# Will this change to a Trainium2 kernel pass its check?

The kernel runs 3 model parts in a row (tinystar, lstm, stablelm) on the 8 cores of one Trainium2 chip. It is written with Tile and Bass and kept as a source tree under src/, which a build step joins into one file. The check builds it, runs it in the instruction-level simulator with the race detector on, and compares the outputs with a reference. The source before the change passes.

## The change

~~~diff
--- a/src/schedule.py
+++ b/src/schedule.py
@@ -8,7 +8,7 @@
 from src.stablelm import inputs as s_inputs, load as s_load, plan as s_plan, project as s_project, qkv as s_qkv, rope, score, soft, value
 from src.stablelm.config import CHUNKS, HELD, K as K_BLOCKS, LOADS, SCORES, TURNS, VALUES
 from src.tinystar import attend, ffn, finish, load as t_load, plan as t_plan, project as t_project, qkv as t_qkv
-from src.tinystar.config import LAYERS, P, RUN
+from src.tinystar.config import LAYERS
 STAGES = ["setup"] + [f"t{i}.{s}" for i in range(LAYERS) for s in ("norm", "qkv", "attend", "proj", "up", "down")]
 STAGES += ["hand"] + [f"l{s}" for s in range(STEPS)] + ["end"]
 def all_spans():
@@ -22,7 +22,6 @@
     x_in = t_load.tokens(k)
     t_load.norms(k)
     t_load.weights(k, 0, "kv")
-    k.stream.hold(x_in[P - RUN :])
     t_load.weights(k, 0, "q")
     t_load.vectors(k)
     with k.exchange.session({f"kv{i}": k.arena.tile(f"t_kv_all{i}")[:] for i in range(LAYERS)}):
@@ -42,7 +41,6 @@
             if layer == 0:
                 for part in ("kv", "q"):
                     t_load.weights(k, 1, part)
-                s_load.weights(k)
                 l_load.input_weight(k)
             else:
                 l_load.weights(k)
@@ -53,7 +51,7 @@
             hT = t_qkv.normed(k, layer, 1)
             ffn.mlp(k, layer, hT, WARM_NORM if layer + 1 < LAYERS else 0)
             if layer == 1:
-                ahead.loads("down", None)
+                ahead.loads("down")
     return finish.rounded(k)
 def lstm(k, y0, y0T, between):
     slots = {n: flat(k.arena.tile(f"l_xT{n[1]}"), 2) for n in ("x1", "x2")}
@@ -66,23 +64,28 @@
         twice = l_start.state(k)
         l_start.own_block(k)
         between.turns("hand")
+        s_load.weights(k, "q", slots["x2"])
         states, banks = [k.arena.tile("l_state0")[:]], l_step.input_parts(k, 0)
         for s in range(STEPS):
             if s == 2:
                 l_project.step_rows(k, 1, states[2])
                 s_inputs.gather(k)
+            if s == 1:
+                s_load.weights(k, "k", states[1])
             l_step.state_part(k, s, banks, states[s])
             mine, twice = l_step.cell(k, s, banks, twice)
             states.append(l_step.spread(k, s, mine))
             between.sends(s, y0)
-            between.loads(s, slots["x3"] if s == HELD else None)
+            if s == HELD:
+                s_load.weights(k, "v", slots["x3"])
+            between.loads(s)
             if s not in (0, 2):
                 l_project.step_rows(k, s - 1, states[s])
             between.first(s)
             if s % PAIR == 1 and s + 1 < STEPS:
                 banks = l_step.input_parts(k, s + 1)
             between.then(s)
-            if s < 2:
+            if s == 0:
                 warm.products(k, WARM_EXCHANGE, 2)
         l_project.step_rows(k, STEPS - 1, states[STEPS])
         between.last()
@@ -96,9 +99,7 @@
             s_load.values(self.k, chunk - CHUNKS)
     def turn(self, chunk):
         s_load.turn(self.k, chunk, self.raw.pop(chunk))
-    def loads(self, s, arrived):
-        if arrived is not None:
-            self.k.stream.hold(arrived)
+    def loads(self, s):
         for chunk in LOADS.get(s, ()):
             self.load(chunk)
     def turns(self, s):
@@ -132,10 +133,11 @@
         self.turns(s)
         if s in SCORES:
             score.past(k, self.ps, self.qd, range(*SCORES[s]))
+        if s == 3:
+            self.p = soft.softmax(k, score.stored(k, self.ps))
         if s == 4:
-            p = soft.softmax(k, score.stored(k, self.ps))
             self.new_ps = value.new_part(k, self.qkv)
-            self.pd, self.ps = value.columns(k, p), value.start(k)
+            self.pd, self.ps = value.columns(k, self.p), value.start(k)
             self.values(s)
         if s == 5:
             s_load.out_weight(k)
--- a/src/stablelm/config.py
+++ b/src/stablelm/config.py
@@ -12,9 +12,9 @@
 CHUNK = 16
 CHUNKS = SEQS // CHUNK
 TURN = 4
-LOADS = {"down": (0, 1), 2: (2, 3, 4, 5, 6, 7), 3: (8, 9, 10, 11, 12), 4: (13, 14, 15)}
-TURNS = {"hand": (0, 1), "qkv": (2, 3, 4), 3: (5, 6), 4: (7,)}
+LOADS = {"down": (0, 1), 2: (2, 3, 4, 5, 6, 7), 3: (8, 9, 10), 4: (11, 12, 13, 14, 15)}
+TURNS = {"hand": (0, 1), "qkv": (2, 3), 3: (4, 5, 6, 7)}
 HELD = 2
-SCORES = {3: (0, 5), 4: (5, 8)}
+SCORES = {3: (0, 8)}
 VALUES = {4: (0, 4), 5: (4, 8)}
 
--- a/src/stablelm/load.py
+++ b/src/stablelm/load.py
@@ -9,10 +9,10 @@
         k.nc.sync.dma_start(out=bias[:, i * OWN_WIDTH : (i + 1) * OWN_WIDTH], in_=k.ins[f"stablelm_b_{name}"].unsqueeze(0))
     for i, name in enumerate(("cos", "sin")):
         k.nc.sync.dma_start(out=turn[:, i * ROT : (i + 1) * ROT], in_=k.ins[f"stablelm_{name}"].to_broadcast([P, ROT]))
-def weights(k):
-    tile = k.arena.tile("s_w_qkv")
-    src = lambda name: k.ins[f"stablelm_w_{name}"].rearrange("(k p) n -> p k n", p=P)
-    k.stream.load(tile, *[(tile[:, :, i * OWN_WIDTH : (i + 1) * OWN_WIDTH], src(name)) for i, name in enumerate("qkv")])
+def weights(k, name, arrived):
+    tile, at = k.arena.tile("s_w_qkv"), "qkv".index(name) * OWN_WIDTH
+    k.stream.hold(arrived)
+    k.stream.load(tile, (tile[:, :, at : at + OWN_WIDTH], k.ins[f"stablelm_w_{name}"].rearrange("(k p) n -> p k n", p=P)))
 def out_weight(k):
     tile = k.arena.tile("s_w_o")
     k.stream.load(tile, (tile[:], k.ins["stablelm_w_o"].rearrange("(k p) n -> p k n", p=P)))
--- a/src/stablelm/plan.py
+++ b/src/stablelm/plan.py
@@ -1,13 +1,13 @@
 from src.common import norm, params
 from src.common.arena import Span
 from src.common.kit import BF16, CORES, F32
-from src.stablelm.config import CHUNK, CHUNKS, HALF, HEAD, HI, K, LO, LOADS, OWN, OWN_WIDTH, P, PAST, ROT, SCORES, SEQS, TURNS
+from src.stablelm.config import CHUNK, CHUNKS, HALF, HEAD, HI, K, LO, LOADS, OWN, OWN_WIDTH, P, PAST, ROT, SEQS, TURNS
 PARAM_ROWS = 2 * K
 BANKS = {"s_params": (6,), "s_norm": (6, 7), "s_qkv": (4,), "s_qT": (6,), "s_scores": (7,), "s_soft": (4,), "s_pT": (7,), "s_new": (6,), "s_values": (4,), "s_out": (4,)}
 def spans():
     out = norm.spans("s", HALF, "l2", "l2") + params.spans("s", PARAM_ROWS, "hand", "hand", "l2")
     out += [
-        Span("s_w_qkv", [P, K, 3 * OWN_WIDTH], BF16, "t0.attend", "l2"),
+        Span("s_w_qkv", [P, K, 3 * OWN_WIDTH], BF16, "hand", "l2"),
         Span("s_w_o", [P, K, OWN_WIDTH], BF16, "l5", "l7"),
         Span("s_b_qkv", [1, 3 * OWN_WIDTH], BF16, "hand", "l2"),
         Span("s_turn", [P, 2 * ROT], BF16, "hand", "l2"),
@@ -19,11 +19,11 @@
         Span("s_q", [P, OWN_WIDTH], BF16, "l3", "l3"),
         Span("s_prod", [P, OWN_WIDTH], F32, "l3", "l3"),
         Span("s_own", [P, OWN], F32, "hand", "l4"),
-        Span("s_qd", [P, SEQS, 2, OWN], BF16, "l3", "l4"),
+        Span("s_qd", [P, SEQS, 2, OWN], BF16, "l3", "l3"),
         Span("s_new", [P, 8, OWN], F32, "l3", "l4"),
-        Span("s_sT", [P, SEQS * OWN], F32, "l4", "l4"),
-        Span("s_p", [P, LO, OWN, HI], BF16, "l4", "l4"),
-        Span("s_e", [P, OWN, LO, HI], F32, "l4", "l4"),
+        Span("s_sT", [P, SEQS * OWN], F32, "l3", "l3"),
+        Span("s_p", [P, LO, OWN, HI], BF16, "l3", "l4"),
+        Span("s_e", [P, OWN, LO, HI], F32, "l3", "l3"),
         Span("s_pd", [P, SEQS, LO, OWN], BF16, "l4", "l5"),
         Span("s_pv", [P, OWN_WIDTH], BF16, "l4", "l4"),
         Span("s_mixT", [P, 2, P], BF16, "l5", "l5"),
@@ -35,7 +35,7 @@
     stage = lambda s: {"down": "t1.down", "hand": "hand", "qkv": "l2"}.get(s, f"l{s}")
     turned = {c: stage(s) for s, chunks in TURNS.items() for c in chunks}
     come = {c: stage(s) for s, chunks in LOADS.items() for c in chunks}
-    out += [Span(f"s_k{i}", [P, CHUNK, LO * HEAD], BF16, turned[i], "l3" if i < SCORES[3][1] else "l4") for i in range(CHUNKS)]
+    out += [Span(f"s_k{i}", [P, CHUNK, LO * HEAD], BF16, turned[i], "l3") for i in range(CHUNKS)]
     out += [Span(f"s_raw{i}", [P, CHUNK, LO * HEAD], BF16, come[i], turned[i]) for i in range(CHUNKS)]
     out += [Span(f"s_v{i}", [P, CHUNK, LO * HEAD], BF16, come[CHUNKS + i], "l5") for i in range(CHUNKS)]
     return out
~~~

## Review

The change moves the loads of s_w_qkv, the softmax stage and several span lifetimes. Which files make up src, so that the stream code can be opened?

~~~text
$ wc -l src/*
    1 src/NAME
  206 src/build.py
   68 src/common/arena.py
   19 src/common/consts.py
   40 src/common/exchange.py
   21 src/common/kit.py
   32 src/common/norm.py
    8 src/common/order.py
   26 src/common/params.py
   35 src/common/stream.py
    7 src/common/transpose.py
   17 src/common/warm.py
   11 src/lstm/config.py
   20 src/lstm/load.py
   29 src/lstm/plan.py
   24 src/lstm/project.py
   37 src/lstm/start.py
   45 src/lstm/step.py
   12 src/main.py
  165 src/schedule.py
    9 src/stablelm/cache.py
   19 src/stablelm/config.py
    8 src/stablelm/inputs.py
   33 src/stablelm/load.py
   41 src/stablelm/plan.py
   15 src/stablelm/project.py
   22 src/stablelm/qkv.py
   12 src/stablelm/rope.py
   41 src/stablelm/score.py
   23 src/stablelm/soft.py
   43 src/stablelm/value.py
   37 src/tinystar/attend.py
   11 src/tinystar/config.py
   47 src/tinystar/ffn.py
   21 src/tinystar/finish.py
   20 src/tinystar/grid.py
   58 src/tinystar/load.py
   26 src/tinystar/mix.py
   41 src/tinystar/peak.py
   40 src/tinystar/plan.py
   25 src/tinystar/project.py
   45 src/tinystar/qkv.py
 1460 total
~~~

The listing gives src/common/stream.py 35 lines, and the change calls hold and load from it. What do hold and load emit, on which queue, and with what ordering?

~~~text
$ cat -n src/common/stream.py | sed -n '1,35p'
1	from src.common.arena import Span
2	from src.common.kit import BF16
3	from src.common.order import behind
4	SLOTS, SLOT_ELEMS = 16, 3072
5	DEPTH = 4
6	def spans(first, last):
7	    return [Span(f"ring{i}", [128, SLOT_ELEMS], BF16, first, last[i]) for i in range(SLOTS)]
8	def corner(ap):
9	    return ap[(slice(0, 1),) * len(ap.shape)]
10	class Stream:
11	    def __init__(self, k):
12	        self.k, self.live, self.gate, self.last = k, {}, None, None
13	        self.slots = self.loads = 0
14	        self.sems = [k.tc.alloc_semaphore(f"stream{i}") for i in range(DEPTH)]
15	    def hold(self, arrived):
16	        self.gate = arrived
17	    def load(self, tile, *parts):
18	        k, sem = self.k, self.sems[self.loads % DEPTH]
19	        if self.gate is not None:
20	            k.nc.gpsimd.tensor_copy(out=corner(tile[:]), in_=corner(self.gate))
21	            self.gate = None
22	        with k.tc.tile_critical(name=f"load{self.loads}", done={(sem, 16 * len(parts)): [tile[:]]}) as section:
23	            for out, src in parts:
24	                k.nc.sync.dma_start(out=out, in_=src).then_inc(sem, 16)
25	        if self.last is not None:
26	            behind(k, section, self.last, "stream order")
27	        self.last = section
28	        self.loads += 1
29	    def ring(self, name, shape, *parts):
30	        tile = self.k.arena.fresh(f"ring{self.slots % SLOTS}", shape, BF16)
31	        self.slots += 1
32	        self.load(tile, *[(tile[:] if cut is None else tile[:, cut], src) for cut, src in parts])
33	        self.live[name] = tile
34	    def take(self, name):
35	        return self.live.pop(name)
~~~

In src/common/stream.py lines 18 to 28, the gate of load is a gpsimd copy into the tile's corner. The listing gives src/schedule.py 165 lines, and the change edits it most. In which order does the old source emit stages and loads?

~~~text
$ cat -n src/schedule.py | sed -n '1,80p'
1	from src.common import consts, stream, warm
2	from src.common.arena import Arena
3	from src.common.exchange import Exchange
4	from src.common.order import by_hand
5	from src.common.stream import Stream
6	from src.lstm import load as l_load, plan as l_plan, project as l_project, start as l_start, step as l_step
7	from src.lstm.config import PAIR, PARTS, STEPS
8	from src.stablelm import inputs as s_inputs, load as s_load, plan as s_plan, project as s_project, qkv as s_qkv, rope, score, soft, value
9	from src.stablelm.config import CHUNKS, HELD, K as K_BLOCKS, LOADS, SCORES, TURNS, VALUES
10	from src.tinystar import attend, ffn, finish, load as t_load, plan as t_plan, project as t_project, qkv as t_qkv
11	from src.tinystar.config import LAYERS, P, RUN
12	STAGES = ["setup"] + [f"t{i}.{s}" for i in range(LAYERS) for s in ("norm", "qkv", "attend", "proj", "up", "down")]
13	STAGES += ["hand"] + [f"l{s}" for s in range(STEPS)] + ["end"]
14	def all_spans():
15	    return consts.spans("setup", "end") + warm.spans("setup", "l2") + stream.spans("setup", RING_LAST) + t_plan.spans() + l_plan.spans() + s_plan.spans()
16	RING_LAST = {i: "t1.proj" for i in range(2, 6)} | {i: "t1.up" for i in range(6, 12)} | {i: "t1.down" for i in (0, 1, 12, 13, 14, 15)}
17	WARM_NORM, WARM_EXCHANGE, WARM_INPUT = 12, 12, 24
18	def flat(tile, lead):
19	    names = " ".join("abc"[: len(tile.shape) - lead])
20	    return tile[:].rearrange(f"p r {names} -> p r ({names})") if len(tile.shape) > 3 else tile[:]
21	def tinystar(k, ahead):
22	    x_in = t_load.tokens(k)
23	    t_load.norms(k)
24	    t_load.weights(k, 0, "kv")
25	    k.stream.hold(x_in[P - RUN :])
26	    t_load.weights(k, 0, "q")
27	    t_load.vectors(k)
28	    with k.exchange.session({f"kv{i}": k.arena.tile(f"t_kv_all{i}")[:] for i in range(LAYERS)}):
29	        for layer in range(LAYERS):
30	            hT = t_qkv.normed(k, layer, 0, x_in if layer == 0 else None)
31	            if layer == 0:
32	                t_load.blanks(k)
33	            with by_hand(k, "PE"):
34	                every = t_qkv.keys_values(k, layer, hT)
35	                qz, out = t_qkv.queries(k, layer, hT)
36	                warm.products(k, WARM_EXCHANGE, 1)
37	            if layer == 0:
38	                t_load.mask(k)
39	            k.stream.hold(every)
40	            for part in ("o", "up", "down"):
41	                t_load.weights(k, layer, part)
42	            if layer == 0:
43	                for part in ("kv", "q"):
44	                    t_load.weights(k, 1, part)
45	                s_load.weights(k)
46	                l_load.input_weight(k)
47	            else:
48	                l_load.weights(k)
49	            keys, values = t_qkv.spread(k, every)
50	            mixT = attend.attend(k, qz, keys, values)
51	            out = t_project.attention_out(k, layer, mixT)
52	            warm.products(k, WARM_NORM, 0, out)
53	            hT = t_qkv.normed(k, layer, 1)
54	            ffn.mlp(k, layer, hT, WARM_NORM if layer + 1 < LAYERS else 0)
55	            if layer == 1:
56	                ahead.loads("down", None)
57	    return finish.rounded(k)
58	def lstm(k, y0, y0T, between):
59	    slots = {n: flat(k.arena.tile(f"l_xT{n[1]}"), 2) for n in ("x1", "x2")}
60	    slots |= {f"state{s}": k.arena.tile(f"l_state{s}")[:] for s in range(1, STEPS + 1)}
61	    slots |= {"x3": k.arena.tile("s_x")[:], "mixT": flat(k.arena.tile("s_mixT_all"), 2)}
62	    slots |= {"y0": finish.buffer(k), "y2": s_project.buffer(k)} | {f"y1{n}": l_project.buffer(k, n) for n in range(len(PARTS))}
63	    with k.exchange.session(slots), by_hand(k, "PE", "DVE", "ACT", "POOL"):
64	        l_start.inputs(k, y0T)
65	        warm.products(k, WARM_INPUT, 2)
66	        twice = l_start.state(k)
67	        l_start.own_block(k)
68	        between.turns("hand")
69	        states, banks = [k.arena.tile("l_state0")[:]], l_step.input_parts(k, 0)
70	        for s in range(STEPS):
71	            if s == 2:
72	                l_project.step_rows(k, 1, states[2])
73	                s_inputs.gather(k)
74	            l_step.state_part(k, s, banks, states[s])
75	            mine, twice = l_step.cell(k, s, banks, twice)
76	            states.append(l_step.spread(k, s, mine))
77	            between.sends(s, y0)
78	            between.loads(s, slots["x3"] if s == HELD else None)
79	            if s not in (0, 2):
80	                l_project.step_rows(k, s - 1, states[s])
~~~

The second half of src/schedule.py holds the class whose loads and then the change edits. Which calls stand in each step of that class?

~~~text
$ cat -n src/schedule.py | sed -n '81,160p'
81	            between.first(s)
82	            if s % PAIR == 1 and s + 1 < STEPS:
83	                banks = l_step.input_parts(k, s + 1)
84	            between.then(s)
85	            if s < 2:
86	                warm.products(k, WARM_EXCHANGE, 2)
87	        l_project.step_rows(k, STEPS - 1, states[STEPS])
88	        between.last()
89	class Between:
90	    def __init__(self, k):
91	        self.k, self.raw = k, {}
92	    def load(self, chunk):
93	        if chunk < CHUNKS:
94	            self.raw[chunk] = s_load.keys(self.k, chunk)
95	        else:
96	            s_load.values(self.k, chunk - CHUNKS)
97	    def turn(self, chunk):
98	        s_load.turn(self.k, chunk, self.raw.pop(chunk))
99	    def loads(self, s, arrived):
100	        if arrived is not None:
101	            self.k.stream.hold(arrived)
102	        for chunk in LOADS.get(s, ()):
103	            self.load(chunk)
104	    def turns(self, s):
105	        for chunk in TURNS.get(s, ()):
106	            self.turn(chunk)
107	    def sends(self, s, y0):
108	        if s == 3:
109	            finish.send(self.k, y0)
110	        if s == PARTS[0][1] + 1:
111	            l_project.send(self.k, 0)
112	        if s == PARTS[1][1] + 1:
113	            l_project.send(self.k, 1)
114	    def first(self, s):
115	        k = self.k
116	        if s == 2:
117	            warm.products(k, WARM_INPUT, 2)
118	            hT, self.ps = s_qkv.normed(k), s_qkv.start(k)
119	            s_qkv.products(k, self.ps, hT, range(K_BLOCKS))
120	        if s == 5:
121	            self.values(s)
122	            self.mixT = value.mix(k, self.ps, self.new_ps)
123	    def then(self, s):
124	        k = self.k
125	        if s == 2:
126	            self.turns("qkv")
127	            self.qkv = s_qkv.rows(k, self.ps)
128	            rope.turn(k, self.qkv)
129	        if s == 3:
130	            self.qd, self.ps = score.columns(k, self.qkv), score.start(k)
131	            score.new_key(k, self.qkv)
132	        self.turns(s)
133	        if s in SCORES:
134	            score.past(k, self.ps, self.qd, range(*SCORES[s]))
135	        if s == 4:
136	            p = soft.softmax(k, score.stored(k, self.ps))
137	            self.new_ps = value.new_part(k, self.qkv)
138	            self.pd, self.ps = value.columns(k, p), value.start(k)
139	            self.values(s)
140	        if s == 5:
141	            s_load.out_weight(k)
142	            finish.store(k)
143	        if s == 6:
144	            l_project.store(k, 0)
145	        if s == 7:
146	            s_project.output(k, self.mixT)
147	    def values(self, s):
148	        value.past(self.k, self.ps, self.pd, range(*VALUES[s]))
149	    def last(self):
150	        k = self.k
151	        l_project.send(k, 2)
152	        s_project.store(k)
153	        l_project.store(k, 1)
154	        l_project.store(k, 2)
155	def run(tc, ctx, kit):
156	    k = kit
157	    k.arena = Arena(tc, ctx, all_spans(), STAGES, t_plan.BANKS | l_plan.BANKS | s_plan.BANKS)
158	    k.stream, k.exchange, k.params = Stream(k), Exchange(k), {}
159	    k.consts = consts.Consts(k)
160	    warm.clear(k)
~~~

A new hazard shows: load line 20 writes the whole tile's corner, so gates for k and v would hit the q columns. The file src/stablelm/load.py holds weights, keys, turn and values. Which queues and engines do those use before the change?

~~~text
$ cat -n src/stablelm/load.py | sed -n '1,33p'
1	from src.common.kit import U32
2	from src.common.params import Params
3	from src.stablelm.config import CHUNK, K, LO, OWN_WIDTH, P, ROT, TURN
4	def vectors(k):
5	    rows = lambda name: k.ins[f"stablelm_{name}"].rearrange("(n p) -> n p", p=P)
6	    k.params["s"] = Params(k, "s", [(n, K, [(rows(n), 0, 0)]) for n in ("g_a", "b_a")])
7	    bias, turn = k.arena.tile("s_b_qkv"), k.arena.tile("s_turn")
8	    for i, name in enumerate("qkv"):
9	        k.nc.sync.dma_start(out=bias[:, i * OWN_WIDTH : (i + 1) * OWN_WIDTH], in_=k.ins[f"stablelm_b_{name}"].unsqueeze(0))
10	    for i, name in enumerate(("cos", "sin")):
11	        k.nc.sync.dma_start(out=turn[:, i * ROT : (i + 1) * ROT], in_=k.ins[f"stablelm_{name}"].to_broadcast([P, ROT]))
12	def weights(k):
13	    tile = k.arena.tile("s_w_qkv")
14	    src = lambda name: k.ins[f"stablelm_w_{name}"].rearrange("(k p) n -> p k n", p=P)
15	    k.stream.load(tile, *[(tile[:, :, i * OWN_WIDTH : (i + 1) * OWN_WIDTH], src(name)) for i, name in enumerate("qkv")])
16	def out_weight(k):
17	    tile = k.arena.tile("s_w_o")
18	    k.stream.load(tile, (tile[:], k.ins["stablelm_w_o"].rearrange("(k p) n -> p k n", p=P)))
19	def cache(k, name, chunk):
20	    view = k.ins[f"stablelm_{name}_past"].rearrange("b h (s l) e -> (h s) b (l e)", l=LO)
21	    return view[:, chunk * CHUNK : (chunk + 1) * CHUNK, :]
22	def keys(k, chunk):
23	    raw = k.arena.tile(f"s_raw{chunk}")
24	    k.stream.load(raw, (raw[:], cache(k, "k", chunk)))
25	    return raw
26	def turn(k, chunk, raw):
27	    out = k.arena.tile(f"s_k{chunk}")
28	    for b in range(0, CHUNK, TURN):
29	        flat = lambda t: t[:, b : b + TURN, :].rearrange("p b f -> p (b f)").bitcast(U32)
30	        k.nc.vector.transpose(out=flat(out), in_=flat(raw))
31	def values(k, chunk):
32	    tile = k.arena.tile(f"s_v{chunk}")
33	    k.stream.load(tile, (tile[:], cache(k, "v", chunk)))
~~~

The file src/stablelm/qkv.py reads s_w_qkv. Which slices of the weight tile enter the products, and does row 0, column 0 belong to q?

~~~text
$ cat -n src/stablelm/qkv.py | sed -n '1,22p'
1	from src.common import norm
2	from src.stablelm.config import EPS, HALF, K, KHALF, OWN_WIDTH, P
3	CUTS = ((0, 512), (512, 3 * OWN_WIDTH))
4	def normed(k):
5	    a, p = k.arena, k.params["s"]
6	    unit = norm.centre(k, "s", a.tile("s_x")[:].rearrange("p c f -> p (c f)"), HALF, EPS, 512)
7	    return norm.turned(k, "s", unit, a.tile("s_hT"), p.col("g_a"), p.col("b_a"), KHALF)
8	def start(k):
9	    ps, bias = k.arena.bank("s_qkv", [P, 3 * OWN_WIDTH]), k.arena.tile("s_b_qkv")
10	    for lo, hi in CUTS:
11	        k.nc.tensor.matmul(ps[:, lo:hi], lhsT=k.consts.ones[:], rhs=bias[:, lo:hi], start=True, stop=False)
12	    return ps
13	def products(k, ps, hT, blocks):
14	    w = k.arena.tile("s_w_qkv")
15	    for i in blocks:
16	        for lo, hi in CUTS:
17	            k.nc.tensor.matmul(ps[:, lo:hi], lhsT=hT[:, i, :], rhs=w[:, i, lo:hi], start=False, stop=i == K - 1)
18	def rows(k, ps):
19	    out = k.arena.tile("s_qkv")
20	    for lo, hi in CUTS:
21	        k.nc.vector.tensor_copy(out[:, lo:hi], ps[:, lo:hi])
22	    return out
~~~

Where does src/lstm/start.py gather x2, so that the POOL gate for q cannot block its own arrival?

~~~text
$ cat -n src/lstm/start.py | sed -n '1,37p'
1	import concourse.bass as bass
2	from src.common.kit import ALU, BF16, CORES
3	from src.lstm.config import G, GATES, K, P, SEQS, SKIP, SOURCE_K
4	from src.tinystar.config import BLOCK, RUN
5	def inputs(k, y0T):
6	    k.exchange.gather("x1", y0T[:, 1].rearrange("p k j -> p (k j)"), "R p f -> S p R f")
7	    k.exchange.gather("x2", y0T[:, 2:4].rearrange("p i k j -> p (i k j)"), "R p f -> S p R f")
8	def rows(k, i, first, count):
9	    a, out = k.arena, []
10	    while count:
11	        block, at = divmod(first, BLOCK)
12	        n = min(count, BLOCK - at)
13	        tile = a.tile("l_xT1")[:, :, i, :] if block == 0 else a.tile("l_xT2")[:, :, block - 1, i, :]
14	        out.append((tile[:, at // RUN : (at + n) // RUN, :], n))
15	        first, count = first + n, count - n
16	    return out
17	def own_block(k):
18	    a, mine = k.arena, bass.ds(k.nc.gpsimd.partition_id() % SOURCE_K, 1)
19	    own = a.tile("l_x_own")[:].rearrange("p (i c j) -> p i c j", c=CORES, j=RUN)
20	    k.nc.gpsimd.dma_start(out=own[:, 0], in_=a.tile("l_xT1")[:, :, mine, :].rearrange("p c k j -> p c (k j)"))
21	    for i in range(2):
22	        k.nc.gpsimd.dma_start(out=own[:, 1 + i], in_=a.tile("l_xT2")[:, :, i, mine, :].rearrange("p c k j -> p c (k j)"))
23	def state(k):
24	    a, nc = k.arena, k.nc
25	    ps = a.bank("l_start", [P, K + 2, SEQS], BF16)
26	    ident = k.consts.ident[:SEQS, :SEQS]
27	    nc.tensor.transpose(ps[:, K + 1, 0:GATES], a.tile("l_b_in")[:], k.consts.ident[:GATES, :GATES])
28	    bias = a.tile("l_bias")
29	    for g in range(GATES):
30	        nc.vector.tensor_scalar(out=bias[:, g : g + 1], in0=ps[:, K + 1, g : g + 1], scalar1=1.0 if g == G else 0.5, scalar2=None, op0=ALU.mult)
31	    for i in range(K):
32	        nc.tensor.transpose(ps[:, i, :], a.tile("l_h0")[:, i * P : (i + 1) * P], ident)
33	    nc.tensor.transpose(ps[:, K, :], a.tile("l_c0")[:], ident)
34	    nc.vector.tensor_copy(a.tile("l_state0")[:], ps[:, 0:K, :])
35	    cell = a.fresh("l_cell0")
36	    nc.vector.tensor_scalar(out=cell[:], in0=ps[:, K, :], scalar1=2.0, scalar2=None, op0=ALU.mult)
37	    return cell
~~~

Softmax moves from step 4 to step 3. Which tiles and banks do the score functions touch, so that the new spans of s_qd and s_sT can be judged?

~~~text
$ cat -n src/stablelm/score.py | sed -n '1,41p'
1	from src.common.kit import ALU, AX, BF16
2	from src.stablelm import cache
3	from src.stablelm.config import CHUNK, CHUNKS, HEAD, HI, LO, OWN, OWN_WIDTH, P, PAIR, SEQS
4	def own_heads(k):
5	    ident = k.consts.ident_f32[:].rearrange("p (h x) -> p h x", h=OWN)
6	    k.nc.vector.tensor_reduce(out=k.arena.tile("s_own")[:], in_=ident, axis=AX.X, op=ALU.add)
7	def spread(k, out, src):
8	    b, n = out.shape[1], out.shape[2]
9	    own = k.arena.tile("s_own")[:].unsqueeze(1).unsqueeze(1).to_broadcast([P, b, n, OWN])
10	    k.nc.vector.tensor_tensor(out=out, in0=src.rearrange("p n b -> p b n").unsqueeze(3).to_broadcast([P, b, n, OWN]), in1=own, op=ALU.mult)
11	def new_key(k, qkv):
12	    nc, a = k.nc, k.arena
13	    prod = a.tile("s_prod")
14	    nc.vector.tensor_tensor(out=prod[:], in0=qkv[:, 0:OWN_WIDTH], in1=qkv[:, OWN_WIDTH : 2 * OWN_WIDTH], op=ALU.mult)
15	    nc.vector.tensor_reduce(out=a.tile("s_new")[:, 0, :], in_=prod[:].rearrange("p (h e) -> p h e", e=HEAD), axis=AX.X, op=ALU.add)
16	def columns(k, qkv):
17	    nc, a = k.nc, k.arena
18	    q, qd = a.tile("s_q"), a.tile("s_qd")
19	    nc.vector.tensor_copy(q[:], qkv[:, 0:OWN_WIDTH])
20	    ps = a.bank("s_qT", [P, 2, SEQS], BF16)
21	    halves = q[:].rearrange("p (f two) -> p two f", two=2)
22	    for par in range(2):
23	        nc.tensor.transpose(ps[:, par, :], halves[:, par, :], k.consts.ident[:])
24	    spread(k, qd[:], ps[:])
25	    return qd
26	def start(k):
27	    return k.arena.bank("s_scores", [P, SEQS, OWN])
28	def past(k, ps, qd, chunks):
29	    tile = lambda chunk: k.arena.tile(f"s_k{chunk}")
30	    def products(chunk):
31	        keys = tile(chunk)[:].rearrange("p b (l two) -> p b two l", two=2)
32	        for b in range(CHUNK):
33	            s = chunk * CHUNK + b
34	            for par in range(2):
35	                last = k.nc.tensor.matmul(ps[:, s, :], lhsT=keys[:, b, par, :], rhs=qd[:, s, par, :], start=par == 0, stop=par == 1)
36	        return last
37	    cache.run(k, "s_scores", chunks, tile, products, ps, qd)
38	def stored(k, ps):
39	    sT = k.arena.tile("s_sT")
40	    k.nc.vector.tensor_copy(sT[:].rearrange("p (b h) -> p b h", h=OWN), ps[:])
41	    return sT
~~~

The span s_p now starts at l3 and s_e ends at l3. Which tiles and banks does the softmax read and write?

~~~text
$ cat -n src/stablelm/soft.py | sed -n '1,23p'
1	from src.common.kit import ACT, ALU, AX, BF16
2	from src.stablelm.config import HI, LO, OWN, P, PAST, SCALE, SEQS
3	NEW, TOP, BIAS, WEIGHT, TOTAL, RECIP, SUM = range(7)
4	def softmax(k, sT):
5	    nc, a = k.nc, k.arena
6	    ps, new, e, p = a.bank("s_soft", [P, OWN, PAST]), a.tile("s_new"), a.tile("s_e"), a.tile("s_p")
7	    by_head = sT[:].rearrange("p (b h) -> p h b", h=OWN)
8	    for h in range(OWN):
9	        nc.tensor.transpose(ps[:, h, :], by_head[:, h, :], k.consts.ident_f32[:])
10	    nc.vector.tensor_reduce(out=new[:, TOP, :], in_=ps[:], axis=AX.X, op=ALU.max)
11	    nc.vector.tensor_tensor(out=new[:, TOP, :], in0=new[:, TOP, :], in1=new[:, NEW, :], op=ALU.max)
12	    nc.vector.tensor_scalar(out=new[:, BIAS, :], in0=new[:, TOP, :], scalar1=-SCALE, scalar2=None, op0=ALU.mult)
13	    flat = lambda t, h: t[:, h].rearrange("p l s -> p (l s)")
14	    for h in range(OWN):
15	        nc.scalar.activation(out=flat(e, h), in_=ps[:, h, :], func=ACT.Exp, bias=new[:, BIAS, h : h + 1], scale=SCALE, accum_out=new[:, SUM, h : h + 1])
16	    nc.vector.tensor_tensor(out=new[:, WEIGHT, :], in0=new[:, NEW, :], in1=new[:, TOP, :], op=ALU.subtract)
17	    nc.scalar.activation(out=new[:, WEIGHT, :], in_=new[:, WEIGHT, :], func=ACT.Exp, scale=SCALE)
18	    nc.vector.tensor_tensor(out=new[:, TOTAL, :], in0=new[:, SUM, :], in1=new[:, WEIGHT, :], op=ALU.add)
19	    nc.vector.reciprocal(out=new[:, RECIP, :], in_=new[:, TOTAL, :])
20	    nc.vector.tensor_tensor(out=new[:, WEIGHT, :], in0=new[:, WEIGHT, :], in1=new[:, RECIP, :], op=ALU.mult)
21	    for h in range(OWN):
22	        nc.vector.tensor_scalar(out=p[:, :, h, :], in0=e[:, h], scalar1=new[:, RECIP, h : h + 1], scalar2=None, op0=ALU.mult)
23	    return p
~~~

The value stage stays at steps 4 and 5 but now reads a stored s_p. Does src/stablelm/value.py touch s_qd, s_sT or s_e after l3?

~~~text
$ cat -n src/stablelm/value.py | sed -n '1,43p'
1	from src.common.kit import ALU, BF16, F32
2	from src.stablelm import cache
3	from src.stablelm.config import CHUNK, CHUNKS, HEAD, HI, LO, OWN, OWN_WIDTH, P, SEQS
4	from src.stablelm.score import spread
5	from src.stablelm.soft import WEIGHT
6	def columns(k, p):
7	    nc, a = k.nc, k.arena
8	    ps, pd = a.bank("s_pT", [P, LO, SEQS], BF16), a.tile("s_pd")
9	    for lo in range(LO):
10	        nc.tensor.transpose(ps[:, lo, :], p[:, lo].rearrange("p h s -> p (h s)"), k.consts.ident[:])
11	    spread(k, pd[:], ps[:])
12	    return pd
13	def new_part(k, qkv):
14	    nc, a = k.nc, k.arena
15	    pv = a.tile("s_pv")
16	    view = lambda t: t.rearrange("p (h e) -> p h e", e=HEAD)
17	    share = a.tile("s_new")[:, WEIGHT, :].unsqueeze(2).to_broadcast([P, OWN, HEAD])
18	    nc.vector.tensor_tensor(out=view(pv[:]), in0=view(qkv[:, 2 * OWN_WIDTH :]), in1=share, op=ALU.mult)
19	    ps = a.bank("s_new", [P, 2, SEQS], BF16)
20	    for n in range(2):
21	        nc.tensor.transpose(ps[:, n, :], pv[:, n * P : (n + 1) * P], k.consts.ident[:])
22	    return ps
23	def start(k):
24	    return k.arena.bank("s_values", [P, SEQS, 2, OWN])
25	def past(k, ps, pd, chunks):
26	    tile = lambda chunk: k.arena.tile(f"s_v{chunk}")
27	    def products(chunk):
28	        for b in range(CHUNK):
29	            s = chunk * CHUNK + b
30	            for pair in range(LO // 2):
31	                lhsT, rhs = tile(chunk)[:, b, pair * P : (pair + 1) * P], pd[:, s, 2 * pair : 2 * pair + 2, :]
32	                last = k.nc.tensor.matmul(ps[:, s], lhsT=lhsT, rhs=rhs, start=pair == 0, stop=pair == 1)
33	        return last
34	    cache.run(k, "s_values", chunks, tile, products, ps, pd)
35	def mix(k, past_ps, new_ps):
36	    nc, a = k.nc, k.arena
37	    odd, half, mine = a.tile("s_odd"), a.tile("s_mix_half"), a.tile("s_mixT")
38	    nc.vector.tensor_copy(odd[:], past_ps[HEAD:P, :, 1, :])
39	    by_pair = lambda t: t.rearrange("p s (n h2) -> p h2 n s", h2=2)
40	    for h2 in range(2):
41	        nc.vector.tensor_tensor(out=half[h2 * HEAD : (h2 + 1) * HEAD], in0=by_pair(past_ps[0:HEAD, :, 0, :])[:, h2], in1=by_pair(odd[:])[:, h2], op=ALU.add)
42	    nc.vector.tensor_tensor(out=mine[:], in0=half[:], in1=new_ps[:], op=ALU.add)
43	    return k.exchange.gather("mixT", mine[:].rearrange("p n s -> p (n s)")).rearrange("p c (n s) -> p c n s", n=2)
~~~

Lines of score.py, soft.py and value.py show s_qd, s_sT and s_e used only up to the softmax, and s_p read by value.columns at step 4, matching the new spans. The corner hazard weighs most. Does the whole of src hold another writer of s_w_qkv, or another caller of corner or hold, that would restore q element 0, 0, 0 after the gates for k and v?

~~~text
$ grep -rnE 's_w_qkv|corner\(|\.hold\(|s_load\.weights' src
src/schedule.py:25:    k.stream.hold(x_in[P - RUN :])
src/schedule.py:39:            k.stream.hold(every)
src/schedule.py:45:                s_load.weights(k)
src/schedule.py:101:            self.k.stream.hold(arrived)
src/common/stream.py:8:def corner(ap):
src/common/stream.py:20:            k.nc.gpsimd.tensor_copy(out=corner(tile[:]), in_=corner(self.gate))
src/stablelm/plan.py:10:        Span("s_w_qkv", [P, K, 3 * OWN_WIDTH], BF16, "t0.attend", "l2"),
src/stablelm/load.py:13:    tile = k.arena.tile("s_w_qkv")
src/stablelm/qkv.py:14:    w = k.arena.tile("s_w_qkv")
~~~

The grep over src lists no other writer of s_w_qkv: load.py line 13 names it for the load, stream.py line 20 copies the gate's corner into the tile's corner, qkv.py line 14 names it for the products. Nothing restores q's element after the k and v gates. Open are the check's tolerance and the search for a placement. Does the changed kernel deliver a wrong y2?

## Verdict

1. The change splits the s_w_qkv load into q, k and v, each behind a gate, and moves the last three score chunks and the softmax to step 3.
2. Before, one load without a gate wrote all three parts.
3. Now stream.py line 20 copies the gate into corner(tile[:]), element 0, 0, 0 of the whole tile. In load.py q has index 0, so this is a q weight.
4. The q load overwrites its own gate. The k and v loads write columns from OWN_WIDTH and 2 * OWN_WIDTH, so the value from state 1, then that from x3, stays there.
5. qkv.py line 17 multiplies with it at step 2, and the grep shows no writer that restores it. One column of that product is wrong on each core.
6. POOL order: start.py line 7 gathers x2 before the q gate, and the spread of step 0 precedes the k gate; a cycle is unlikely.
7. Lifetimes: score.py, soft.py and value.py use s_qd, s_sT and s_e no later than the softmax at l3, closed.
8. Memory at l3: the placement search is open.
9. The tolerance was not seen; the error in y2 likely exceeds it.

Forecast: wrong values.

## The check

~~~text
tile_stack_tinystar_lstm_stablelm.py: 40 modules, 1297 lines
Relative error of output 0 in the simulator: 4.514e-03
Relative error of output 1 in the simulator: 4.790e-03
Relative error of output 2 in the simulator: 2.191e-02
E   AssertionError: relative error 2.191286e-02 > 2e-2 in output 2
E   assert 0.02191286009428159 < 0.02
1 failed
~~~

## Finding the cause

The run names output 2 at relative error 2.191e-02 against a limit of 2e-2, while outputs 0 and 1 stay near 4.8e-03, which fits the wrong q weight. A patch in stream.py line 20 would use the first part's corner. Which parts do other gated loads pass, as slices or whole tiles?

~~~text
$ cat -n src/tinystar/load.py | sed -n '1,58p'
1	import numpy as np
2	import concourse.bass as bass
3	from src.common.kit import ALU, BF16, CORES, F32
4	from src.common.params import Params
5	from src.tinystar import peak
6	from src.tinystar.config import BLOCKS, CHUNKS, DOWN_ROWS, HEAD, HIDDEN, KH, KW, LAYERS, MASKED, P, RUN, UP_COLS, WIDTH
7	NORMS = ("g_a", "b_a", "g_m", "b_m")
8	def norms(k):
9	    raw, cols = k.arena.tile("t_norms_in"), k.arena.tile("t_norms")
10	    for i, name in enumerate(NORMS):
11	        k.nc.sync.dma_start(out=raw[:, i], in_=k.ins[f"tinystar_{name}"].rearrange("l (p k) -> p l k", p=P))
12	    k.nc.scalar.copy(out=cols[:], in_=raw[:])
13	def tokens(k):
14	    a, nc = k.arena, k.nc
15	    x_in = a.tile("t_x_in")
16	    view = k.ins["tinystar_x"].rearrange("(i c j) d -> i c j d", i=BLOCKS, c=CORES)
17	    for i in range(BLOCKS):
18	        queue, pid = (nc.sync, k.pid) if i % 2 else (nc.scalar, k.pid_act)
19	        queue.dma_start(out=x_in[RUN * i : RUN * (i + 1), :], in_=view[i, bass.ds(pid, 1), :, :].rearrange("c j d -> (c j) d"))
20	    nc.gpsimd.tensor_copy(a.tile("t_x")[:], x_in[:])
21	    return x_in
22	def vectors(k):
23	    rows = lambda name: k.ins[f"tinystar_{name}"].rearrange("l (n p) -> (l n) p", p=P)
24	    entries = [("b_q", LAYERS * KW, [(rows("b_q"), 0, 0)]), ("b_up", LAYERS * KH, [(rows("b_up"), 0, 0)])]
25	    entries += [("b_kv", LAYERS, [(k.ins["tinystar_b_k"], 0, 0), (k.ins["tinystar_b_v"], 0, HEAD)])]
26	    k.params["t"] = Params(k, "t", entries)
27	    bias = k.arena.tile("t_bias")
28	    for i, name in enumerate(("b_o", "b_down")):
29	        src = k.ins[f"tinystar_{name}"].rearrange("l d -> (l d)").unsqueeze(0)
30	        k.nc.sync.dma_start(out=bias[:, i * LAYERS * WIDTH : (i + 1) * LAYERS * WIDTH], in_=src)
31	def mask(k):
32	    a, nc = k.arena, k.nc
33	    table = nc.inline_tensor(np.repeat(RUN * np.arange(CORES), P).reshape(CORES, P).astype(np.float32), name="core_table")
34	    nc.sync.dma_start(out=a.tile("t_core")[:], in_=table[bass.ds(k.pid, 1), :].rearrange("o p -> p o"))
35	    order = a.tile("t_order")
36	    nc.gpsimd.iota(order[:], pattern=[[P, CHUNKS], [-1, RUN]], base=0, channel_multiplier=1, allow_small_or_imprecise_dtypes=True)
37	    nc.gpsimd.tensor_scalar(out=a.tile("t_mask")[:], in0=order[:], scalar1=a.tile("t_core")[:], scalar2=MASKED, op0=ALU.is_gt, op1=ALU.mult)
38	def blanks(k):
39	    k.nc.gpsimd.memset(k.arena.tile("t_qz")[:], 0.0)
40	    k.nc.gpsimd.memset(k.arena.tile("t_values")[:], 1.0)
41	    peak.constants(k)
42	def weights(k, layer, part):
43	    w = lambda name: k.ins[f"tinystar_w_{name}"][layer]
44	    by_k = lambda ap: ap.rearrange("(k p) n -> p k n", p=P)
45	    by_p = lambda ap: ap.rearrange("(p k) n -> p k n", p=P)
46	    s = k.stream
47	    if part == "kv":
48	        s.ring(f"kv{layer}", [P, 2, KW, HEAD], (0, by_p(w("k"))), (1, by_p(w("v"))))
49	    if part in ("q", "o"):
50	        view = (by_p if part == "q" else by_k)(w(part))
51	        for half in range(2):
52	            s.ring(f"{part}{layer}{half}", [P, KW // 2, WIDTH], (None, view[:, half * KW // 2 : (half + 1) * KW // 2, :]))
53	    if part == "up":
54	        for i in range(HIDDEN // UP_COLS):
55	            s.ring(f"up{layer}{i}", [P, KW, UP_COLS], (None, by_p(w("up"))[:, :, i * UP_COLS : (i + 1) * UP_COLS]))
56	    if part == "down":
57	        for i in range(KH // DOWN_ROWS):
58	            s.ring(f"down{layer}{i}", [P, DOWN_ROWS, WIDTH], (None, by_k(w("down"))[:, i * DOWN_ROWS : (i + 1) * DOWN_ROWS, :]))
~~~

src/tinystar/load.py line 52 shows the o and q loads passing one whole-tile part, and line 48 shows kv with two; src/schedule.py line 39 gates the o load. There the first part's corner equals the tile's corner. Does gating the first part's own corner bring output 2 below 2e-2?

The assertion names output 2, relative error 2.191e-02 over 2e-2; outputs 0 and 1 are within it, so the fault lies in stablelm. The new src/stablelm/load.py weights loads q, k and v into column ranges of one tile, each behind a hold. src/common/stream.py line 20 writes the held value into corner(tile[:]), element 0, 0, 0, a q weight. The q load covers its own gate; the k and v loads write from columns 256 and 512 on, so the gates of states[1] and x3 leave a state value, then an x3 value, where the q weight was. qkv.py line 17 multiplies with it on each core. The gates also write no byte of the k and v loads.

~~~diff
--- a/src/common/stream.py
+++ b/src/common/stream.py
@@ -17,7 +17,7 @@
     def load(self, tile, *parts):
         k, sem = self.k, self.sems[self.loads % DEPTH]
         if self.gate is not None:
-            k.nc.gpsimd.tensor_copy(out=corner(tile[:]), in_=corner(self.gate))
+            k.nc.gpsimd.tensor_copy(out=corner(parts[0][0]), in_=corner(self.gate))
             self.gate = None
         with k.tc.tile_critical(name=f"load{self.loads}", done={(sem, 16 * len(parts)): [tile[:]]}) as section:
             for out, src in parts:
~~~

The check likely passes: each gate writes a byte range that its own load then overwrites, so the q weight stays intact and output 2 likely falls to about 5e-03, near outputs 0 and 1. The k and v loads likely wait for their gates, which likely brings no cycle.

~~~text
tile_stack_tinystar_lstm_stablelm.py: 40 modules, 1297 lines
Relative error of output 0 in the simulator: 4.514e-03
Relative error of output 1 in the simulator: 4.790e-03
Relative error of output 2 in the simulator: 5.901e-03
1 passed
~~~

## Why

The change splits the s_w_qkv load into q, k and v, each behind a gate. Line 20 of src/common/stream.py copied each gate value into the corner of the whole tile, an element of q. The q load overwrites that element; the k and v loads write other columns, so a gate value stayed as a q weight, used at src/stablelm/qkv.py line 17. The check failed with 2.191e-02 in output 2, over 2e-2; with line 20 writing to the first part's corner, that error was 5.901e-03 and the check passed. The runs do not separate the k gate from the v gate, nor the overwritten weight from an altered order of those loads. Every gate value lay inside what its own load wrote where the check passed, and two lay outside where it failed.

Read before the verdict: src/common/stream.py:1-35, src/schedule.py:1-80, src/schedule.py:81-160, src/stablelm/load.py:1-33, src/stablelm/qkv.py:1-22, src/lstm/start.py:1-37, src/stablelm/score.py:1-41, src/stablelm/soft.py:1-23, src/stablelm/value.py:1-43.
